# Will this change to a Trainium2 kernel pass its check?

The kernel runs 4 model parts in a row (aimv2, gmlpb, mamba370, rnnt) on the 8 cores of one Trainium2 chip. It is written with Tile and Bass and kept as a source tree under src/, which a build step joins into one file. The check builds it, runs it in the instruction-level simulator with the race detector on, and compares the outputs with a reference. The source before the change passes.

## The change

~~~diff
--- a/src/aimv2/attention.py
+++ b/src/aimv2/attention.py
@@ -22,37 +22,50 @@
     def exp(self):
         self.p, self.pt = self.env.tile("att_p"), self.env.tile("att_pt")
         self.env.nc.scalar.activation(out=self.p[:], in_=self.s[:, :T], func=ACT.Exp, bias=self.bias, accum_out=self.total)
-    def turn(self, h):
-        nc, self.ps = self.env.nc, self.env.bank(self.t_banks[h], [128, 8, 128], BF16)
-        for j in range(HALF):
-            nc.tensor.transpose(out=self.ps[:, j, :], in_=self.p[:, 128 * (HALF * h + j) : 128 * (HALF * h + j + 1)], identity=self.env.consts.ident[:])
-        (nc.vector.tensor_copy if h else nc.scalar.copy)(out=self.pt[:, HALF * h : HALF * h + HALF, :], in_=self.ps[:, :HALF, :])
+    def turn(self):
+        nc, self.ps = self.env.nc, [self.env.bank(b, [128, 8, 128], BF16) for b in self.t_banks]
+        for h, ps in enumerate(self.ps):
+            for j in range(HALF):
+                nc.tensor.transpose(out=ps[:, j, :], in_=self.p[:, 128 * (HALF * h + j) : 128 * (HALF * h + j + 1)], identity=self.env.consts.ident[:])
+            nc.vector.tensor_copy(out=self.pt[:, HALF * h : HALF * h + HALF, :], in_=ps[:, :HALF, :])
     def values(self):
-        nc, self.o = self.env.nc, self.env.tile("att_o")
-        o = self.ps[:, HALF : HALF + 2, :].rearrange("p a b -> p (a b)").bitcast(F32)
+        nc = self.env.nc
+        self.acc = self.ps[1][:, HALF : HALF + 2, :].rearrange("p a b -> p (a b)").bitcast(F32)
         for j in range(TILES):
-            nc.tensor.matmul(o, self.pt[:, j, :], self.qkv.v[:, j, :], start=j == 0, stop=j == TILES - 1)
-        nc.vector.reciprocal(out=self.inv, in_=self.total)
-        nc.vector.tensor_scalar(out=self.o[:], in0=o, scalar1=self.inv, scalar2=None, op0=ALU.mult)
+            nc.tensor.matmul(self.acc, self.pt[:, j, :], self.qkv.v[:, j, :], start=j == 0, stop=j == TILES - 1)
+    def inverse(self):
+        self.env.nc.vector.reciprocal(out=self.inv, in_=self.total)
+    def divide(self):
+        self.o = self.env.tile("att_o")
+        self.env.nc.scalar.activation(out=self.o[:], in_=self.acc, func=ACT.Copy, scale=self.inv)
+    def turn_back(self, bank):
+        self.back = bank[:, HALF + 2, :]
+        self.env.nc.tensor.transpose(out=self.back, in_=self.o[:], identity=self.env.consts.ident[:])
     def emit(self):
-        ps = self.ps[:, HALF + 2, :]
-        self.env.nc.tensor.transpose(out=ps, in_=self.o[:], identity=self.env.consts.ident[:])
-        self.env.nc.scalar.copy(out=self.out, in_=ps.rearrange("p (c n) -> p c n", c=self.out.shape[1]))
+        self.env.nc.scalar.copy(out=self.out, in_=self.back.rearrange("p (c n) -> p c n", c=self.out.shape[1]))
 def pipelined(env, qkv, mix, tiles):
     blocks = [Block(env, qkv, mix, i, 3 * (n % 2), (6, 7)) for n, i in enumerate(tiles)]
-    blocks[0].scores()
-    blocks[0].top_of_row()
+    for b in blocks[:2]:
+        b.scores()
+        b.top_of_row()
+    blocks[0].exp()
+    qkv.finish()
     for n, b in enumerate(blocks):
-        b.exp()
         if n + 1 < len(blocks):
-            blocks[n + 1].scores()
-            blocks[n + 1].top_of_row()
+            blocks[n + 1].exp()
+        b.turn()
+        if n:
+            blocks[n - 1].turn_back(b.ps[0])
+        if n + 2 < len(blocks):
+            blocks[n + 2].scores()
+            blocks[n + 2].top_of_row()
+        b.values()
+        b.inverse()
         if n:
             blocks[n - 1].emit()
-        b.turn(0)
-        b.turn(1)
-        b.values()
-    blocks[-1].emit()
+        b.divide()
+    b.turn_back(b.ps[1])
+    b.emit()
 def in_background(env, qkv, mix, tiles):
     for i in tiles:
         b = Block(env, qkv, mix, i, 4, (7, 7))
@@ -61,11 +74,13 @@
         yield
         b.exp()
         yield
-        b.turn(0)
-        b.turn(1)
+        b.turn()
         yield
         b.values()
+        b.inverse()
+        b.divide()
         yield
+        b.turn_back(b.ps[1])
         b.emit()
         yield
 
--- a/src/aimv2/norm_in.py
+++ b/src/aimv2/norm_in.py
@@ -31,9 +31,9 @@
     def turn(self):
         self.ps = []
         for xn in self.xn:
-            ps = self.banks.tile([128, DK, 128], BF16)
+            ps, dims = self.banks.tile([128, DK, 128], BF16), xn[:].rearrange("t (p k) -> t k p", k=DK)
             for k in range(DK):
-                self.env.nc.tensor.transpose(out=ps[:, k, :], in_=xn[:, 128 * k : 128 * k + 128], identity=self.env.consts.ident[:])
+                self.env.nc.tensor.transpose(out=ps[:, k, :], in_=dims[:, k, :], identity=self.env.consts.ident[:])
             self.ps.append(ps)
     def store(self, pair):
         for j, ps in enumerate(self.ps):
@@ -45,17 +45,20 @@
         warm(env, 14)
         for n in range(pairs):
             self.squares(n)
+            qkv.store()
             if n:
                 self.store(n - 1)
             self.scale(n)
             self.turn()
-            if n == 0:
+            if n == 1:
                 qkv.fold()
             if n < 2:
                 warm(env, 5)
             qkv.after_pair(n - 1)
         self.store(pairs - 1)
+        qkv.store()
         qkv.after_pair(pairs - 1)
+        qkv.store()
 def own_x(env, part):
     xo, x, pid = env.tile(f"x_own_{part}"), env.ins["aimv2_x"], env.pid
     for at, n, base in {"ab": ((0, A, 0), (A, B, B0)), "c": ((0, C, C0),)}[part]:
--- a/src/aimv2/plan.py
+++ b/src/aimv2/plan.py
@@ -6,6 +6,8 @@
         "x": Buf([128, 1024], BF16, "start", "a_norm", 10),
         "xn": Buf([128, 1024], BF16, "a_norm", "a_norm", 4),
         "x_sq": Buf([128, 1024], BF16, "a_norm", "a_norm", 2),
+        "g_a16": Buf([128, DK], BF16, "start", "a_norm"),
+        "g_a": Buf([128, DK], F32, "start", "a_norm"),
         "x_rs": Buf([128, 2], F32, "start", "a_norm", 4),
         "hT": Buf([128, DK, T], BF16, "a_norm", "a_oproj"),
         "w_qkv": Buf([128, 3, DK, E], BF16, "start", "a_oproj"),
@@ -47,5 +49,5 @@
         }
         for half in range(2):
             b[f"y0_{part}{half}"] = Buf([n, 512], BF16, "g_in" if part == "ab" else "r_in", "end")
-    return b | vectors.bufs("aimv2", 16, "start", "a_norm", "m_in")
+    return b | vectors.bufs("aimv2", 8, "start", "a_att", "m_in")
 
--- a/src/aimv2/qkv.py
+++ b/src/aimv2/qkv.py
@@ -1,21 +1,29 @@
 from src.aimv2.config import DK, E, SCALE
 from src.common.env import ACT, ALU
 class Qkv:
-    def __init__(self, env, vec):
-        self.env, self.vec = env, vec
+    def __init__(self, env):
+        self.env, self.waiting = env, []
         self.hT, self.w = env.tile("hT"), env.tile("w_qkv")
         self.qT, self.kT, self.v = (env.tile(n) for n in ("qT", "kT", "v"))
         self.banks = env.banks([2, 3, 4, 5])
     def load(self, key):
-        self.env.stream.load(self.w[:, "qkv".index(key)], self.env.ins[f"aimv2_w_{key}"].rearrange("(k p) e -> p k e", p=128))
+        self.env.stream.load(self.w[:, "qkv".index(key)], self.env.ins[f"aimv2_w_{key}"].rearrange("(p k) e -> p k e", k=DK))
+    def load_gain(self):
+        self.gain16, self.gain = self.env.tile("g_a16"), self.env.tile("g_a")
+        self.env.stream.load(self.gain16[:], self.env.ins["aimv2_g_a"].rearrange("(p k) -> p k", k=DK))
     def fold(self):
+        self.env.nc.vector.tensor_copy(out=self.gain[:], in_=self.gain16[:])
         for k in range(DK):
-            self.env.nc.vector.tensor_scalar(out=self.w[:, :, k, :], in0=self.w[:, :, k, :], scalar1=self.vec.col("g_a", k), scalar2=None, op0=ALU.mult)
+            self.env.nc.vector.tensor_scalar(out=self.w[:, :, k, :], in0=self.w[:, :, k, :], scalar1=self.gain[:, k : k + 1], scalar2=None, op0=ALU.mult)
     def project(self, j, t0, n):
         nc, ps, dst = self.env.nc, self.banks.tile([128, 512]), (self.qT, self.kT)[j]
         for k in range(DK):
             nc.tensor.matmul(ps[:, :n], self.w[:, j, k, :], self.hT[:, k, t0 : t0 + n], start=k == 0, stop=k == DK - 1)
-        nc.scalar.activation(out=dst[:, t0 : t0 + n], in_=ps[:, :n], func=ACT.Copy, scale=1.0 if j else SCALE)
+        self.waiting.append((dst[:, t0 : t0 + n], ps[:, :n], 1.0 if j else SCALE))
+    def store(self):
+        for out, ps, scale in self.waiting:
+            self.env.nc.scalar.activation(out=out, in_=ps, func=ACT.Copy, scale=scale)
+        self.waiting = []
     def value(self, tiles):
         nc, ps = self.env.nc, self.banks.tile([128, 4, E])
         for c, i in enumerate(tiles):
@@ -26,15 +34,18 @@
         if pair == 1:
             self.project(1, 0, 512)
         if pair == 2:
-            self.value(range(4))
             self.project(0, 0, 512)
         if pair == 3:
             self.project(1, 512, 512)
         if pair == 4:
             self.project(1, 1024, 256)
-            self.project(0, 512, 256)
-            self.value(range(4, 8))
-            self.value(range(8, 10))
+    def finish(self):
+        self.banks = self.env.banks([6, 7])
+        for tiles in (range(4), range(4, 8), range(8, 10)):
+            self.value(tiles)
+        self.project(0, 512, 256)
+        self.store()
     def query_c(self):
         self.project(0, 768, 512)
+        self.store()
 
--- a/src/aimv2/stages.py
+++ b/src/aimv2/stages.py
@@ -11,16 +11,17 @@
 class Aimv2:
     def __init__(self, env):
         self.env, ins = env, env.ins
-        self.vec = Vectors(env, "aimv2", [("g_a", ins["aimv2_g_a"], 128), ("g_m", ins["aimv2_g_m"], 128)])
-        self.qkv, self.mlp = Qkv(env, self.vec), Mlp(env)
+        self.vec = Vectors(env, "aimv2", [("g_m", ins["aimv2_g_m"], 128)])
+        self.qkv, self.mlp = Qkv(env), Mlp(env)
     def attend(self):
         env, qkv = self.env, self.qkv
         norm = NormIn(env, qkv)
         norm.load([0, 1])
-        self.vec.load()
-        for key, tiles in (("k", (2, 3)), ("v", (4, 5)), ("q", (6, 7, 8, 9))):
+        qkv.load_gain()
+        for key, tiles in (("k", (2, 3)), ("q", (4, 5)), ("v", (6, 7, 8, 9))):
             qkv.load(key)
             norm.load(tiles)
+        self.vec.load()
         env.load_pid()
         own = {"ab": own_x(env, "ab")}
         self.mlp.load_up(0, 1)
@@ -28,9 +29,9 @@
         env.stream.load(self.w_o[:], env.ins["aimv2_w_o"].rearrange("(k p) d -> p k d", p=128))
         own["c"] = own_x(env, "c")
         self.mlp.load_up(1, 3)
-        self.vec.turn(7)
         norm.run()
         pipelined(env, qkv, self.mix, PARTS["ab"][1])
+        self.vec.turn(7)
         self.xT = {"ab": own_xT(env, "ab", own["ab"], 6), "c": own_xT(env, "c", own["c"], 7)}
     def cross(self):
         env, got = self.env, self.env.tile("got_ab")
~~~

## Review

The diff rewrites Block and pipelined in attention.py, moving the bank calls, the score calls and the transpose back. Which score banks and PSUM columns does Block use, and which tiles back its totals, bias and output before the lines shown in the hunk?

~~~text
$ cat -n src/aimv2/attention.py | sed -n '1,75p'
1	from src.aimv2.config import CHUNKS, E, T, TILES
2	from src.common.arena import BF16, F32
3	from src.common.env import ACT, ALU, AX
4	from src.common.tokens import A, B0, C0
5	HALF = TILES // 2
6	def owner_view(mix, tile):
7	    t0 = 128 * tile
8	    n, col, t0 = (64, 0, t0) if t0 < B0 else (32, A, t0 - B0) if t0 < C0 else (64, 0, t0 - C0)
9	    return mix[:, t0 // n : (t0 + 128) // n, col : col + n]
10	class Block:
11	    def __init__(self, env, qkv, mix, i, s_bank, t_banks):
12	        self.env, self.qkv, self.i, self.out = env, qkv, i, owner_view(mix, i)
13	        self.s_bank, self.t_banks = s_bank, t_banks
14	    def scores(self):
15	        env, nc, qkv = self.env, self.env.nc, self.qkv
16	        self.s, st = env.bank(self.s_bank, [128, 1536]), env.tile("att_s")
17	        self.bias, self.total, self.inv = (st[:, j : j + 1] for j in range(3))
18	        for t0, n in CHUNKS:
19	            nc.tensor.matmul(self.s[:, t0 : t0 + n], qkv.qT[:, 128 * self.i : 128 * self.i + 128], qkv.kT[:, t0 : t0 + n], start=True, stop=True)
20	    def top_of_row(self):
21	        self.env.nc.vector.tensor_reduce(out=self.bias, in_=self.s[:, :T], axis=AX.X, op=ALU.max, negate=True)
22	    def exp(self):
23	        self.p, self.pt = self.env.tile("att_p"), self.env.tile("att_pt")
24	        self.env.nc.scalar.activation(out=self.p[:], in_=self.s[:, :T], func=ACT.Exp, bias=self.bias, accum_out=self.total)
25	    def turn(self, h):
26	        nc, self.ps = self.env.nc, self.env.bank(self.t_banks[h], [128, 8, 128], BF16)
27	        for j in range(HALF):
28	            nc.tensor.transpose(out=self.ps[:, j, :], in_=self.p[:, 128 * (HALF * h + j) : 128 * (HALF * h + j + 1)], identity=self.env.consts.ident[:])
29	        (nc.vector.tensor_copy if h else nc.scalar.copy)(out=self.pt[:, HALF * h : HALF * h + HALF, :], in_=self.ps[:, :HALF, :])
30	    def values(self):
31	        nc, self.o = self.env.nc, self.env.tile("att_o")
32	        o = self.ps[:, HALF : HALF + 2, :].rearrange("p a b -> p (a b)").bitcast(F32)
33	        for j in range(TILES):
34	            nc.tensor.matmul(o, self.pt[:, j, :], self.qkv.v[:, j, :], start=j == 0, stop=j == TILES - 1)
35	        nc.vector.reciprocal(out=self.inv, in_=self.total)
36	        nc.vector.tensor_scalar(out=self.o[:], in0=o, scalar1=self.inv, scalar2=None, op0=ALU.mult)
37	    def emit(self):
38	        ps = self.ps[:, HALF + 2, :]
39	        self.env.nc.tensor.transpose(out=ps, in_=self.o[:], identity=self.env.consts.ident[:])
40	        self.env.nc.scalar.copy(out=self.out, in_=ps.rearrange("p (c n) -> p c n", c=self.out.shape[1]))
41	def pipelined(env, qkv, mix, tiles):
42	    blocks = [Block(env, qkv, mix, i, 3 * (n % 2), (6, 7)) for n, i in enumerate(tiles)]
43	    blocks[0].scores()
44	    blocks[0].top_of_row()
45	    for n, b in enumerate(blocks):
46	        b.exp()
47	        if n + 1 < len(blocks):
48	            blocks[n + 1].scores()
49	            blocks[n + 1].top_of_row()
50	        if n:
51	            blocks[n - 1].emit()
52	        b.turn(0)
53	        b.turn(1)
54	        b.values()
55	    blocks[-1].emit()
56	def in_background(env, qkv, mix, tiles):
57	    for i in tiles:
58	        b = Block(env, qkv, mix, i, 4, (7, 7))
59	        b.scores()
60	        b.top_of_row()
61	        yield
62	        b.exp()
63	        yield
64	        b.turn(0)
65	        b.turn(1)
66	        yield
67	        b.values()
68	        yield
69	        b.emit()
70	        yield
~~~

Block takes banks 3 * (n % 2) plus (6, 7) in pipelined, but 4 and (7, 7) in in_background at line 58. The new turn takes both t_banks before any transpose, so the background tiles may alias. How does the env.bank called at line 26 make a tile, and does a second call on bank 7 end the first?

~~~text
$ cat -n src/common/env.py | sed -n '1,80p'
1	from contextlib import ExitStack
2	from concourse import mybir
3	from src.common.arena import Arena, Banks
4	ALU, ACT, AX = mybir.AluOpType, mybir.ActivationFunctionType, mybir.AxisListType
5	class Env:
6	    def __init__(self, tc, ins, outs, stages, bufs):
7	        self.tc, self.nc, self.ins, self.outs = tc, tc.nc, ins, outs
8	        self.stack, self.plan = ExitStack(), (stages, bufs)
9	    def __enter__(self):
10	        self.arena = Arena(self, *self.plan)
11	        self.tile, self.bank = self.arena.tile, self.arena.bank
12	        return self
13	    def load_pid(self):
14	        self.pid = self.nc.sync.partition_id()
15	    def __exit__(self, *exc):
16	        return self.stack.__exit__(*exc)
17	    def pool(self, name):
18	        return self.stack.enter_context(self.tc.sbuf_pool(name=name, bufs=1))
19	    def psum_pool(self, name):
20	        return self.stack.enter_context(self.tc.psum_pool(name=name, bufs=1))
21	    def banks(self, banks):
22	        return Banks(self.arena, banks)
~~~

Arena and Banks are imported from src.common.arena at line 3, the probable home of tile placement. What does the arena do when a bank or a buffer is taken again while its earlier tile is still in use?

~~~text
$ cat -n src/common/arena.py | sed -n '1,80p'
1	from dataclasses import dataclass
2	from math import prod
3	from concourse import mybir
4	BF16, F32 = mybir.dt.bfloat16, mybir.dt.float32
5	LIMIT, BANK = 206 * 1024, 2048
6	@dataclass
7	class Buf:
8	    shape: list
9	    dtype: object
10	    born: str
11	    dies: str
12	    slots: int = 1
13	    @property
14	    def bytes(self):
15	        size = prod(self.shape[1:]) * (2 if self.dtype == BF16 else 4)
16	        return (size + 31) // 32 * 32 * self.slots
17	def place(bufs, stages):
18	    at, done = {}, []
19	    for name, b in sorted(bufs.items(), key=lambda kv: (-kv[1].bytes, kv[0])):
20	        lo, hi = stages.index(b.born), stages.index(b.dies)
21	        assert lo <= hi, name
22	        off = 0
23	        for o, size, l, h in sorted(done):
24	            if l <= hi and lo <= h and o < off + b.bytes and off < o + size:
25	                off = o + size
26	        at[name] = off
27	        done.append((off, b.bytes, lo, hi))
28	    top = max(o + s for o, s, _, _ in done)
29	    assert top <= LIMIT, f"SBUF plan needs {top} of {LIMIT} bytes"
30	    return at
31	class Arena:
32	    def __init__(self, env, stages, bufs):
33	        self.bufs, self.at, self.count = bufs, place(bufs, stages), {}
34	        self.sbuf, self.psum = env.pool("arena"), env.psum_pool("banks")
35	    def tile(self, name, shape=None):
36	        b, n = self.bufs[name], self.count.get(name, 0)
37	        self.count[name] = n + 1
38	        off = self.at[name] + b.bytes // b.slots * (n % b.slots)
39	        return self.sbuf.tile(list(shape or b.shape), b.dtype, offset=off, name=f"{name}_{n}")
40	    def bank(self, i, shape, dtype=F32):
41	        n = self.count[i] = self.count.get(i, 0) + 1
42	        return self.psum.tile(list(shape), dtype, offset=BANK * i, name=f"bank{i}_{n}")
43	class Banks:
44	    def __init__(self, arena, banks):
45	        self.arena, self.banks, self.n = arena, list(banks), 0
46	    def tile(self, shape, dtype=F32):
47	        self.n += 1
48	        return self.arena.bank(self.banks[(self.n - 1) % len(self.banks)], shape, dtype)
~~~

env.bank is Arena.bank, whose lines 40 to 42 make a new psum.tile at BANK * i each time, so two calls for bank 7 give two tiles at one offset. The new turn makes both before writing the first. What do the pages in docs say about tiles at one explicit offset and about using the older one afterwards?

~~~text
$ grep -rnE 'offset=|overlap|released|stale|deadlock' docs
(library or docs, not printed)
~~~

That search pointed to docs/trainium-docs/programming-models/02-tile.md, line 29, which refers to a section on tile offsets; it did not state the rule itself. Open hazards: two live bank 7 tiles, banks 6 and 7 between Qkv.finish and Block, and reuse of att_s. What does that page say on offsets and on releases?

~~~text
$ grep -rnE '[Oo]ffset|releas|deadlock|cycle' docs/trainium-docs/programming-models/02-tile.md
(library or docs, not printed)
~~~

The page says a tile with an offset has its first write wait until tiles written earlier on its bytes had their last use. Both bank 7 background tiles are used one after the other in the diff, so only interleaved use would be harmful. The slot counts remain open. How many slots have att_s, att_p, att_pt and att_o, and at which stages do their bytes live?

~~~text
$ cat -n src/aimv2/plan.py | sed -n '1,53p'
1	from src.aimv2.config import DK, E, HEADS, HT, LOADS, PARTS, T, TILES
2	from src.common import vectors
3	from src.common.arena import BF16, F32, Buf
4	def bufs():
5	    b = {
6	        "x": Buf([128, 1024], BF16, "start", "a_norm", 10),
7	        "xn": Buf([128, 1024], BF16, "a_norm", "a_norm", 4),
8	        "x_sq": Buf([128, 1024], BF16, "a_norm", "a_norm", 2),
9	        "x_rs": Buf([128, 2], F32, "start", "a_norm", 4),
10	        "hT": Buf([128, DK, T], BF16, "a_norm", "a_oproj"),
11	        "w_qkv": Buf([128, 3, DK, E], BF16, "start", "a_oproj"),
12	        "qT": Buf([128, T], BF16, "a_qkv", "m_in"),
13	        "kT": Buf([128, T], BF16, "a_qkv", "m_in"),
14	        "v": Buf([128, TILES, E], BF16, "a_qkv", "m_in"),
15	        "att_p": Buf([128, T], BF16, "a_att", "m_in", 2),
16	        "att_pt": Buf([128, TILES, 128], BF16, "a_att", "m_in", 2),
17	        "att_s": Buf([128, 4], F32, "a_att", "m_in", 4),
18	        "att_o": Buf([128, E], BF16, "a_att", "m_in", 2),
19	        "w_o": Buf([128, HEADS, 1024], BF16, "a_norm", "m_in"),
20	        "w_dn0": Buf([128, HT, 512], BF16, "a_qkv", "a_mlp"),
21	        "w_dn1": Buf([128, HT, 512], BF16, "m_out", "end"),
22	        "hid_ab": Buf([128, HT, 96], BF16, "a_mlp", "end"),
23	        "act_ab": Buf([128, 2, 96], F32, "a_mlp", "a_mlp", 3),
24	        "w_guC": Buf([128, 2, DK, 352], BF16, "m_mix", "r_mlp"),
25	        "w_dnC": Buf([128, 3, 1024], BF16, "m_mix", "end"),
26	        "h2_c_all": Buf([128, DK, 512], BF16, "m_mix", "r_mlp"),
27	        "act_c": Buf([128, 512], F32, "r_rec", "end", 2),
28	        "hid_c": Buf([128, 3, 512], BF16, "r_in", "end"),
29	        "part_c": Buf([128, 8, DK, 64], BF16, "r_mlp", "end"),
30	        "sums_c": Buf([128, 8, DK, 64], BF16, "r_mlp", "end"),
31	    }
32	    for i, (_, n) in enumerate(LOADS):
33	        b[f"w_gu{i}"] = Buf([128, 2, DK, 128 * n], BF16, "a_norm", "a_mlp")
34	    for part, att, o, up, end in (("ab", "a_att", "a_oproj", "a_mlp", "end"), ("c", "a_oproj", "m_in", "m_mix", "end")):
35	        n = PARTS[part][0]
36	        b |= {
37	            f"x_own_{part}": Buf([n, 1024], BF16, "a_norm", "a_att"),
38	            f"xT_{part}": Buf([128, DK, n], BF16, "a_att", up),
39	            f"mix_{part}": Buf([128, HEADS, n], BF16, att, up),
40	            f"got_{part}": Buf([128, HEADS, n], BF16, o, up),
41	            f"x2_{part}": Buf([128, DK, n], F32, o, end),
42	            f"xg_{part}": Buf([128, DK, n], BF16, o, up),
43	            f"sq_{part}": Buf([128, DK, n], BF16, o, up),
44	            f"rs_{part}": Buf([128, n], F32, o, up),
45	            f"h2_{part}": Buf([128, DK, n], BF16, o, up),
46	            f"y0T_{part}": Buf([128, DK, n], BF16, "a_mlp" if part == "ab" else "r_mlp", end),
47	        }
48	        for half in range(2):
49	            b[f"y0_{part}{half}"] = Buf([n, 512], BF16, "g_in" if part == "ab" else "r_in", "end")
50	    return b | vectors.bufs("aimv2", 16, "start", "a_norm", "m_in")
~~~

att_s has 4 slots and att_p, att_pt and att_o have 2 each, so the three blocks in flight fit att_s, and each pair in flight fits the others. The diff leaves Qkv.banks on [6, 7] when query_c runs later. Where are query_c and in_background called in stages.py, and which tiles hold banks 6 and 7 there?

~~~text
$ cat -n src/aimv2/stages.py | sed -n '1,80p'
1	from src.aimv2.attention import in_background, pipelined
2	from src.aimv2.config import PARTS
3	from src.aimv2.emit import rows, send
4	from src.aimv2.mlp import Mlp
5	from src.aimv2.mlp_tp import MlpTp
6	from src.aimv2.norm_in import NormIn, own_x, own_xT
7	from src.aimv2.oproj import oproj
8	from src.aimv2.qkv import Qkv
9	from src.common.exchange import exchange
10	from src.common.vectors import Vectors
11	class Aimv2:
12	    def __init__(self, env):
13	        self.env, ins = env, env.ins
14	        self.vec = Vectors(env, "aimv2", [("g_a", ins["aimv2_g_a"], 128), ("g_m", ins["aimv2_g_m"], 128)])
15	        self.qkv, self.mlp = Qkv(env, self.vec), Mlp(env)
16	    def attend(self):
17	        env, qkv = self.env, self.qkv
18	        norm = NormIn(env, qkv)
19	        norm.load([0, 1])
20	        self.vec.load()
21	        for key, tiles in (("k", (2, 3)), ("v", (4, 5)), ("q", (6, 7, 8, 9))):
22	            qkv.load(key)
23	            norm.load(tiles)
24	        env.load_pid()
25	        own = {"ab": own_x(env, "ab")}
26	        self.mlp.load_up(0, 1)
27	        self.w_o, self.mix = env.tile("w_o"), env.tile("mix_ab")
28	        env.stream.load(self.w_o[:], env.ins["aimv2_w_o"].rearrange("(k p) d -> p k d", p=128))
29	        own["c"] = own_x(env, "c")
30	        self.mlp.load_up(1, 3)
31	        self.vec.turn(7)
32	        norm.run()
33	        pipelined(env, qkv, self.mix, PARTS["ab"][1])
34	        self.xT = {"ab": own_xT(env, "ab", own["ab"], 6), "c": own_xT(env, "c", own["c"], 7)}
35	    def cross(self):
36	        env, got = self.env, self.env.tile("got_ab")
37	        exchange(env, [(got[:], self.mix[:])], rearrange="R p S k -> S p R k")
38	        self.qkv.query_c()
39	        mix_c = env.tile("mix_c")
40	        env.background.add("c", in_background(env, self.qkv, mix_c, PARTS["c"][1]))
41	        env.background.add("c", self.rest_of_c(mix_c))
42	        env.background("c", 3)
43	        self.x2, self.h2, first = oproj(env, "ab", self.w_o, got, self.xT["ab"], self.vec, [0, 1], 2)
44	        env.stream.hold(first)
45	    def feed_forward(self):
46	        env = self.env
47	        env.y0T = self.mlp.run(self.h2, self.x2)
48	    def first_rows(self):
49	        self.env.y0_rows = rows(self.env, "ab", self.env.y0T, 0, 3)
50	        self.env.background.add("rest", self.rest())
51	    def rest(self):
52	        env = self.env
53	        send(env, "ab", env.y0_rows, 0, "bg")
54	        yield
55	        yield from self.mlp.project(1, 7)
56	        send(env, "ab", rows(env, "ab", env.y0T, 1, 7), 1, "bg")
57	        yield
58	    def rest_of_c(self, mix):
59	        env, got = self.env, self.env.tile("got_c")
60	        exchange(env, [(got[:], mix[:])], "bg", rearrange="R p S k -> S p R k")
61	        yield
62	        x2, h2, _ = oproj(env, "c", self.w_o, got, self.xT["c"], self.vec, [4, 5], 6)
63	        yield
64	        self.tp = MlpTp(env)
65	        self.tp.load()
66	        yield from self.tp.run(x2, h2)
67	        for half in range(2):
68	            send(env, "c", rows(env, "c", self.tp.y0T, half, 5), half, "bg")
69	            yield
~~~

query_c runs at line 38 before in_background is added at line 40, after own_xT on 6 and 7, so its turn on bank 6 is in plain sequence. The diff also changes norm_in.py: dims, fold at pair 1 and deferred stores. Which banks and tiles do norm and own_xT use?

~~~text
$ cat -n src/aimv2/norm_in.py | sed -n '1,80p'
1	from concourse import bass
2	from src.aimv2.config import D, DK, PARTS, TILES
3	from src.common.arena import BF16
4	from src.common.env import ACT, ALU
5	from src.common.norms import rsqrt
6	from src.common.tables import LOG_EXP, use
7	from src.common.tokens import A, B, B0, C, C0
8	from src.common.warm import warm
9	DVE_SQUARES = (3, 7)
10	class NormIn:
11	    def __init__(self, env, qkv):
12	        self.env, self.qkv, self.banks = env, qkv, env.banks([0, 1])
13	        self.x = [env.tile("x") for _ in range(TILES)]
14	    def load(self, tiles):
15	        for i in tiles:
16	            self.env.stream.load(self.x[i][:], self.env.ins["aimv2_x"][128 * i : 128 * i + 128, :])
17	    def squares(self, pair):
18	        env, self.rs = self.env, self.env.tile("x_rs")
19	        for j in range(2):
20	            i, sq = 2 * pair + j, env.tile("x_sq")
21	            x, total = self.x[i][:], self.rs[:, j : j + 1]
22	            if i in DVE_SQUARES:
23	                env.nc.vector.scalar_tensor_tensor(out=sq[:], in0=x, scalar=1.0, in1=x, op0=ALU.mult, op1=ALU.mult, accum_out=total)
24	            else:
25	                env.nc.scalar.activation(out=sq[:], in_=x, func=ACT.Square, accum_out=total)
26	        rsqrt(env, self.rs[:], self.rs[:], 1.0 / D)
27	    def scale(self, pair):
28	        self.xn = [self.env.tile("xn") for _ in range(2)]
29	        for j in range(2):
30	            self.env.nc.vector.tensor_scalar(out=self.xn[j][:], in0=self.x[2 * pair + j][:], scalar1=self.rs[:, j : j + 1], scalar2=None, op0=ALU.mult)
31	    def turn(self):
32	        self.ps = []
33	        for xn in self.xn:
34	            ps = self.banks.tile([128, DK, 128], BF16)
35	            for k in range(DK):
36	                self.env.nc.tensor.transpose(out=ps[:, k, :], in_=xn[:, 128 * k : 128 * k + 128], identity=self.env.consts.ident[:])
37	            self.ps.append(ps)
38	    def store(self, pair):
39	        for j, ps in enumerate(self.ps):
40	            at = 128 * (2 * pair + j)
41	            self.env.nc.vector.tensor_copy(out=self.qkv.hT[:, :, at : at + 128], in_=ps[:])
42	    def run(self):
43	        env, qkv, pairs = self.env, self.qkv, TILES // 2
44	        use(env, LOG_EXP)
45	        warm(env, 14)
46	        for n in range(pairs):
47	            self.squares(n)
48	            if n:
49	                self.store(n - 1)
50	            self.scale(n)
51	            self.turn()
52	            if n == 0:
53	                qkv.fold()
54	            if n < 2:
55	                warm(env, 5)
56	            qkv.after_pair(n - 1)
57	        self.store(pairs - 1)
58	        qkv.after_pair(pairs - 1)
59	def own_x(env, part):
60	    xo, x, pid = env.tile(f"x_own_{part}"), env.ins["aimv2_x"], env.pid
61	    for at, n, base in {"ab": ((0, A, 0), (A, B, B0)), "c": ((0, C, C0),)}[part]:
62	        env.stream.load(xo[at : at + n, :], x[bass.ds(pid * n + base, n), :])
63	    return xo
64	def own_xT(env, part, xo, bank):
65	    nc, rows, xT = env.nc, PARTS[part][0], env.tile(f"xT_{part}")
66	    ps = env.bank(bank, [128, DK, rows], BF16)
67	    for k in range(DK):
68	        nc.tensor.transpose(out=ps[:, k, :], in_=xo[:, 128 * k : 128 * k + 128], identity=env.consts.ident[:rows, :rows])
69	    nc.scalar.copy(out=xT[:], in_=ps[:])
70	    return xT
~~~

Norm tiles rotate over banks 0 and 1, own_xT uses the bank given, and run calls after_pair(n - 1) after the store of that pair; the bank used by warm and the columns that after_pair awaits are not in these lines. Do the columns projected and deferred in qkv.py cover every qT, kT and v column that scores and values read?

~~~text
$ cat -n src/aimv2/qkv.py | sed -n '1,45p'
1	from src.aimv2.config import DK, E, SCALE
2	from src.common.env import ACT, ALU
3	class Qkv:
4	    def __init__(self, env, vec):
5	        self.env, self.vec = env, vec
6	        self.hT, self.w = env.tile("hT"), env.tile("w_qkv")
7	        self.qT, self.kT, self.v = (env.tile(n) for n in ("qT", "kT", "v"))
8	        self.banks = env.banks([2, 3, 4, 5])
9	    def load(self, key):
10	        self.env.stream.load(self.w[:, "qkv".index(key)], self.env.ins[f"aimv2_w_{key}"].rearrange("(k p) e -> p k e", p=128))
11	    def fold(self):
12	        for k in range(DK):
13	            self.env.nc.vector.tensor_scalar(out=self.w[:, :, k, :], in0=self.w[:, :, k, :], scalar1=self.vec.col("g_a", k), scalar2=None, op0=ALU.mult)
14	    def project(self, j, t0, n):
15	        nc, ps, dst = self.env.nc, self.banks.tile([128, 512]), (self.qT, self.kT)[j]
16	        for k in range(DK):
17	            nc.tensor.matmul(ps[:, :n], self.w[:, j, k, :], self.hT[:, k, t0 : t0 + n], start=k == 0, stop=k == DK - 1)
18	        nc.scalar.activation(out=dst[:, t0 : t0 + n], in_=ps[:, :n], func=ACT.Copy, scale=1.0 if j else SCALE)
19	    def value(self, tiles):
20	        nc, ps = self.env.nc, self.banks.tile([128, 4, E])
21	        for c, i in enumerate(tiles):
22	            for k in range(DK):
23	                nc.tensor.matmul(ps[:, c, :], self.hT[:, k, 128 * i : 128 * i + 128], self.w[:, 2, k, :], start=k == 0, stop=k == DK - 1)
24	        nc.vector.tensor_copy(out=self.v[:, tiles[0] : tiles[-1] + 1, :], in_=ps[:, : len(tiles)])
25	    def after_pair(self, pair):
26	        if pair == 1:
27	            self.project(1, 0, 512)
28	        if pair == 2:
29	            self.value(range(4))
30	            self.project(0, 0, 512)
31	        if pair == 3:
32	            self.project(1, 512, 512)
33	        if pair == 4:
34	            self.project(1, 1024, 256)
35	            self.project(0, 512, 256)
36	            self.value(range(4, 8))
37	            self.value(range(8, 10))
38	    def query_c(self):
39	        self.project(0, 768, 512)
~~~

Every key column and query columns 0 to 511 are stored before pipelined; finish adds values and queries 512 to 767, and query_c adds 768 to 1279. The plan changes the arguments of vectors.bufs from 16 to 8 and from a_norm to a_att. How do Vectors, bufs and warm use these bytes and bank 7?

~~~text
$ grep -rnE 'a_qkv|Vectors|def (bufs|warm|col|turn|load)|Buf\(|\.bank\(|\.banks\(|PARTS|"g_|vec\.|\.env\.tile\(|ident' src/common
src/common/warm.py:1:def warm(env, n, bank=7):
src/common/warm.py:2:    ps = env.bank(bank, [128, 512])
src/common/warm.py:4:        env.nc.tensor.matmul(ps[:], env.consts.ident[:], env.consts.tri[:], start=i == 0, stop=i == n - 1)
src/common/arena.py:48:        return self.arena.bank(self.banks[(self.n - 1) % len(self.banks)], shape, dtype)
src/common/stream.py:6:    def load(self, dst, src):
src/common/consts.py:5:    "one32": Buf([128, 512], F32, "start", "start"),
src/common/consts.py:6:    "ident": Buf([128, 128], BF16, "start", LAST),
src/common/consts.py:7:    "ones": Buf([128, 128], BF16, "start", LAST),
src/common/consts.py:8:    "mean": Buf([128, 128], BF16, "start", LAST),
src/common/consts.py:9:    "tri": Buf([128, 512], BF16, "start", LAST),
src/common/consts.py:10:    "causal": Buf([128, 128], F32, "start", LAST),
src/common/consts.py:11:    "eps": Buf([128, 1], F32, "start", LAST),
src/common/consts.py:19:        self.ident, self.ones, self.tri, self.causal = (env.tile(n) for n in ("ident", "ones", "tri", "causal"))
src/common/consts.py:21:        nc.gpsimd.affine_select(out=self.ident[:], in_=one[:, :128], pattern=[[-1, 128]], compare_op=ALU.is_equal, fill=0.0, base=0, channel_multiplier=1)
src/common/vectors.py:2:def bufs(name, n, born, turned, dies):
src/common/vectors.py:3:    return {f"{name}_rows": Buf([128, 128], BF16, born, turned), f"{name}_cols": Buf([128, n], F32, born, dies)}
src/common/vectors.py:4:class Vectors:
src/common/vectors.py:13:    def load(self):
src/common/vectors.py:17:    def turn(self, bank):
src/common/vectors.py:18:        ps = self.env.bank(bank, [128, 128], BF16)
src/common/vectors.py:19:        self.env.nc.tensor.transpose(out=ps[:], in_=self.rows[:], identity=self.env.consts.ident[:])
src/common/vectors.py:21:    def col(self, key, i=0, rows=128):
src/common/env.py:13:    def load_pid(self):
~~~

warm takes bank 7 and completes its matmuls inside one call; vectors.bufs keeps a 128 by 128 rows tile and n float columns, and the stage list was not shown. In the change, Vectors holds g_m alone while cols has 8 places. Do load, turn and col address the rows and columns that exist?

~~~text
$ cat -n src/common/vectors.py | sed -n '1,30p'
1	from src.common.arena import BF16, F32, Buf
2	def bufs(name, n, born, turned, dies):
3	    return {f"{name}_rows": Buf([128, 128], BF16, born, turned), f"{name}_cols": Buf([128, n], F32, born, dies)}
4	class Vectors:
5	    def __init__(self, env, name, parts):
6	        self.env, self.parts, self.base, self.n = env, parts, {}, 0
7	        for key, ap, chunk in parts:
8	            self.base[key] = self.n
9	            self.n += ap.shape[0] // chunk
10	        self.rows, self.cols = env.tile(f"{name}_rows"), env.tile(f"{name}_cols")
11	        assert self.cols.shape[1] == self.n, (name, self.n)
12	        env.nc.gpsimd.memset(self.rows[:], 0.0)
13	    def load(self):
14	        for key, ap, chunk in self.parts:
15	            k = ap.shape[0] // chunk
16	            self.env.stream.load(self.rows[self.base[key] : self.base[key] + k, :chunk], ap.rearrange("(r c) -> r c", c=chunk))
17	    def turn(self, bank):
18	        ps = self.env.bank(bank, [128, 128], BF16)
19	        self.env.nc.tensor.transpose(out=ps[:], in_=self.rows[:], identity=self.env.consts.ident[:])
20	        self.env.nc.vector.tensor_copy(out=self.cols[:], in_=ps[:, : self.n])
21	    def col(self, key, i=0, rows=128):
22	        c = self.base[key] + i
23	        return self.cols[:rows, c : c + 1]
~~~

Vectors counts its rows from the parts, so g_m alone needs one count equal to cols, asserted at line 11, and turn copies self.n columns after load; those lines do not show another holder of the rows bytes. Block.divide now runs ACT.Copy with a per-partition scale. Does the library accept a tensor scale with Copy, and with which bias rule?

~~~text
$ grep -rnE 'isinstance\(scale|ActivationFunctionType\.Copy|func.*Copy|Copy.*(scale|bias)|scale.*Copy' lib/concourse
(nothing)
~~~

The last search in lib/concourse returned nothing, so whether Copy accepts a tensor scale, and under which bias rule, remains open, with a likely benign outcome. The slot hazards were worked through on printed lines and none fires. Does the whole changed kernel pass the build, the race detector and the comparison?

## Verdict

1. The change runs two score blocks ahead, defers projection stores, moves late projections to banks 6 and 7, and regroups features for the norm, weights and gain.
2. Banks: arena.py:40-42 makes a tile per call. 02-tile.md:48 states that a tile's first write waits for the last use of tiles written earlier on its bytes. In in_background both bank 7 tiles are taken first, but ps[0] is transposed and copied before ps[1] is written, and never returned to. In the loop of pipelined, turn_back uses bank 6 before the next turn, and emit precedes that turn too.
3. Order: in round n, Scalar has exp n+1, emit n-1, divide n; Tensor has turn n, turn_back n-1, scores n+2, values n. Each wait points backwards, so no cycle appears.
4. Slots: att_s has 4 for three blocks; att_p, att_pt and att_o have 2 for two (plan.py:15-18).
5. Projections: the last qkv.store in NormIn.run completes kT, and queries 0 to 511 are stored before it; finish adds v and queries 512 to 767. Banks 2 to 5 are drained before scores. query_c on bank 6 precedes the background (stages.py:38-40).
6. Features: dims, weights and gain all use index p * DK + k; fold precedes the first projection at pair 1. Vectors counts g_m alone (vectors.py:9-11).
7. Heaviest open risk: Copy with a tensor scale in divide; no line decided it, acceptance is likely. The stage list, PARTS and other hT readers were not read either. These stay open, weighed as small.

Forecast: passes.

## The check

~~~text
tile_stack_aimv2_gmlpb_mamba370_rnnt.py: 50 modules, 1520 lines
Relative error of output 0 in the simulator: 3.546e-03
Relative error of output 1 in the simulator: 5.558e-03
Relative error of output 2 in the simulator: 7.279e-03
Relative error of output 3 in the simulator: 8.579e-03
1 passed
~~~

## What the pass rests on

The changed kernel passes, so the Copy with a tensor scale was accepted in this run. Three blocks are now in flight: top_of_row of block n + 2 precedes inverse of block n on Vector, and both use att_s. Does the kernel fix the issue order of its instructions, or may the scheduler move inverse ahead?

~~~text
$ grep -rnE 'manual_schedule|TileContext|schedule|priority|att_s' src
src/main.py:2:from src.schedule import run
src/aimv2/plan.py:19:        "att_s": Buf([128, 4], F32, "a_att", "m_in", 4),
src/aimv2/attention.py:16:        self.s, st = env.bank(self.s_bank, [128, 1536]), env.tile("att_s")
src/schedule.py:21:        with tc.manual_schedule(engines={E.PE, E.Activation, E.DVE, E.SP}):
~~~

src/schedule.py line 21 sets a manual schedule for PE, Activation, DVE and SP, so source order likely holds on Vector, and plan.py line 19 gives att_s 4 slots. Does the two-block lookahead still build when att_s has 2 slots, so that block n + 2 takes the slot of block n?

The slot count of att_s guards the lookahead. Block n + 2 writes its bias in top_of_row before block n has used its total and inv in inverse and divide. With 2 slots both blocks share the same bytes. The first write of the later tile waits for the last use of the earlier one, while inverse of block n stands behind that write on Vector under the manual schedule. Divide on Scalar also needs inv. The kernel should be stopped in the build as a deadlock of tile slots, before any core runs.

~~~diff
--- a/src/aimv2/plan.py
+++ b/src/aimv2/plan.py
@@ -16,7 +16,7 @@
         "v": Buf([128, TILES, E], BF16, "a_qkv", "m_in"),
         "att_p": Buf([128, T], BF16, "a_att", "m_in", 2),
         "att_pt": Buf([128, TILES, 128], BF16, "a_att", "m_in", 2),
-        "att_s": Buf([128, 4], F32, "a_att", "m_in", 4),
+        "att_s": Buf([128, 4], F32, "a_att", "m_in", 2),
         "att_o": Buf([128, E], BF16, "a_att", "m_in", 2),
         "w_o": Buf([128, HEADS, 1024], BF16, "a_norm", "m_in"),
         "w_dn0": Buf([128, HT, 512], BF16, "a_qkv", "a_mlp"),
~~~

Likely a deadlock at the build: Tile's scheduler should report that top_of_row of block 2, a tensor_reduce on Vector, waits for the release of the first att_s tile, whose reciprocal stands behind it on Vector.

~~~text
tile_stack_aimv2_gmlpb_mamba370_rnnt.py: 50 modules, 1520 lines
E   concourse.bass_interp.DeadlockException: Deadlock detected!
E   Tile att_s_2_534 (needed by I-538, InstTensorReduce from src/aimv2/attention.py:21) is waiting for a slot of tag 'offset=206336 bytes=32 bufs=1 align_bytes=32' of pool 'arena' (bufs=1); all of that tag's slots are held by att_s_0_406.
E   Tile bank7_7_556 (needed by I-563, InstMatmult from src/aimv2/attention.py:29) is waiting for a slot of tag 'offset=14336 bytes=2048 bufs=1 align_bytes=32' of pool 'banks' (bufs=1); all of that tag's slots are held by bank7_6_520.
E   If the tiles on a line above must be live at the same time, raise bufs= for their tag or give some of them another tag.
E   If tiles on the same bytes must be live at the same time, give one of them other bytes, for example with offset= or a larger ring window.
Core 0 deadlocked waiting for tile slot att_s_2_534 (space=SB, bytes=4096, tag=Some("offset=206336 bytes=32 bufs=1 align_bytes=32_arena_95")) in I-538
Core 0 deadlocked waiting for tile slot bank7_7_556 (space=PSUM, bytes=262144, tag=Some("offset=14336 bytes=2048 bufs=1 align_bytes=32_banks_98")) in I-563
(cores stuck: [0]; every core's waits and its program are in check.log)
1 failed
~~~

## Why

The changed pipelined in src/aimv2/attention.py emits top_of_row of block n + 2 before inverse and divide of block n. Both blocks need their att_s tile then, and the 4 slots in src/aimv2/plan.py give them different bytes. With 2 slots, Tile's scheduler reported a deadlock at the build: att_s_2_534, needed by the tensor_reduce at line 21, waited for the slot held by att_s_0_406. The reciprocal of block 0 is written later for Vector, which src/schedule.py lists in manual_schedule. The runs do not test 3 slots, nor isolate the bank choices, deferred stores or regrouped features. In these runs, row maxima emitted ahead of an earlier block's reciprocal passed with 4 att_s slots, while the two-block lookahead with 2 slots deadlocked.

Read before the verdict: src/aimv2/attention.py:1-75, src/common/env.py:1-80, src/common/arena.py:1-80, src/aimv2/plan.py:1-53, src/aimv2/stages.py:1-80, src/aimv2/norm_in.py:1-80, src/aimv2/qkv.py:1-45, src/common/vectors.py:1-30.
